# Will this change to a Trainium2 kernel pass its check?

The kernel runs 3 model parts in a row (fnetb, mingru, cerebras) on the 8 cores of one Trainium2 chip. It is written with Tile and Bass and kept as a source tree under src/, which a build step joins into one file. The check builds it, runs it in the instruction-level simulator with the race detector on, and compares the outputs with a reference. The source before the change passes.

## The change

~~~diff
--- a/src/cerebras/finish.py
+++ b/src/cerebras/finish.py
@@ -13,7 +13,7 @@
     for r in range(8):
         ins = c.PE.matmul(out, lhsT=mem["ident"][:], rhs=mem["parts"][:, r, :], start=False, stop=r == 7)
     wait(c.DVE, c.pe, c.pe.by(ins))
-    v = c.dve.by(c.DVE.tensor_tensor(mem["y_own"][:], out, mem["x_own"][:, 0:192], op=A.add))
+    v = c.dve.by(c.DVE.tensor_tensor(mem["y_own"][:], out, mem["x_own"][:], op=A.add))
     wait(c.POOL, c.dve, v)
     c.links.to_root(2, lambda r: mem["all_y"][:, r, :], mem["y_own"][:])
     c.holds(c.pe, *c.names("parts", "ident", "ones", "end_bias"), c.bank[4])
--- a/src/cerebras/intake.py
+++ b/src/cerebras/intake.py
@@ -1,4 +1,3 @@
-from concourse import bass
 from src.common import norm
 from src.common.flip import gained
 from src.common.tick import wait
@@ -6,12 +5,10 @@
 def normalize(core, arrived):
     c, x = core, core.mem["row_in"]
     pieces = [x[:, 0:384], x[:, 384:768]]
-    v = norm.stats(c, pieces, EPS, True, [(c.pool, arrived)] * 2)
+    v = norm.stats(c, pieces, EPS, True, [(c.pool, arrived)] * 2, of="_in")
     wait(c.ACT, c.pool, arrived)
-    counts = norm.scale(c, pieces, True, v)
-    offset = (c.DVE.partition_id() % 4) * 192
-    c.dve.by(c.DVE.tensor_copy(c.mem["x_slice"][:], x[:, bass.ds(offset, 192)]))
-    c.holds(c.dve, x, c.mem["x_slice"])
+    counts = norm.scale(c, pieces, True, v, of="_in")
+    c.holds(c.dve, x)
     c.holds(c.act, x)
     return counts
 def flip(core, counts):
@@ -22,7 +19,7 @@
     for h in (0, 1):
         for i in range(3):
             at = 128 * (3 * h + i)
-            ins = c.PE.matmul(c.bank[h][:, 64 * i : 64 * i + 64], lhsT=mem["rows"][:, at : at + 128], rhs=mem["pick"][:], start=True, stop=True)
+            ins = c.PE.matmul(c.bank[h][:, 64 * i : 64 * i + 64], lhsT=mem["rows_in"][:, at : at + 128], rhs=mem["ident"][0:64, 0:64], start=True, stop=True)
         flipped.append(c.pe.by(ins))
     for h, eng, tick in ((0, c.DVE, c.dve), (1, c.ACT, c.act)):
         wait(eng, c.pe, flipped[h])
@@ -31,6 +28,6 @@
                 ins = gained(c, h, mem["h_t"][:, j, :], c.bank[h][:, 64 * i : 64 * i + 64], c.columns.col(GAIN, j), c.columns.col(BIAS, j))
         tick.by(ins)
         c.holds(tick, mem["h_t"], c.bank[h], mem["cols"])
-    c.holds(c.pe, *c.names("rows", "pick"), c.bank[0], c.bank[1])
+    c.holds(c.pe, *c.names("rows_in", "ident"), c.bank[0], c.bank[1])
     return [c.dve.now, c.act.now]
 
--- a/src/cerebras/out.py
+++ b/src/cerebras/out.py
@@ -1,7 +1,9 @@
+from src.common.arena import BF
 from src.common.tick import wait
 def project(core):
     c, mem, out = core, core.mem, core.bank[0][:, 0:192]
     w = c.stream.use("co")
+    wait(c.PE, c.pool, c.sliced)
     c.PE.matmul(out, lhsT=mem["ident"][:], rhs=mem["x_slice"][:], start=True, stop=False)
     c.PE.matmul(out, lhsT=mem["ones"][:], rhs=mem["o_bias"][:], start=False, stop=False)
     wait(c.PE, *c.links.mix.now)
@@ -14,13 +16,14 @@
     c.holds(c.pe, *c.names("ident", "x_slice", "ones", "o_bias", "all_mix"), c.bank[0])
     return v
 def exchange(core, summed):
-    c, mem, x = core, core.mem, core.mem["x_own"]
+    c, mem, x = core, core.mem, core.mem["x_sent"]
     out = c.bank[0][:, 0:192]
     wait(c.DVE, c.pe, summed)
-    c.DVE.tensor_copy(x[:, 0:192], out)
-    v = c.dve.by(c.DVE.bn_stats(x[:, 192:198], out))
+    c.DVE.tensor_copy(x[:, 0:96].bitcast(BF), out)
+    v = c.dve.by(c.DVE.bn_stats(x[:, 96:102], out))
+    c.dve.by(c.DVE.tensor_copy(mem["x_own"][:], out))
     wait(c.POOL, c.dve, v)
     c.links.gather(c.links.x, mem["all_x"][:], x[:])
-    c.holds(c.dve, x, c.bank[0])
+    c.holds(c.dve, x, mem["x_own"], c.bank[0])
     c.holds(c.pool, x, mem["all_x"])
 
--- a/src/cerebras/plan.py
+++ b/src/cerebras/plan.py
@@ -1,14 +1,15 @@
 from src.common.arena import BF, F32
 TENSORS = {
     "v_bias": ("const", 5440, (1, 384), BF), "o_bias": ("const", 6208, (1, 192), BF), "ones32": ("const", 6592, (128, 1), F32),
-    "pick": ("const", 6624, (128, 64), BF), "parity": ("const", 6752, (128, 192), BF),
+    "parity": ("const", 6624, (128, 192), BF),
     "flipped_keys": ("keys", 0, (128, 192, 128), BF), "values": ("values", 0, (128, 96, 256), BF),
-    "row_in": ("act", 16896, (128, 768), BF), "all_mix": ("act", 25728, (128, 8, 192), BF), "parts": ("act", 25728, (128, 8, 192), BF),
-    "all_x": ("act", 6144, (128, 8, 198), F32), "h_t": ("act", 3072, (128, 12, 64), BF), "q_t": ("act", 4608, (128, 192), BF),
-    "k_t": ("act", 4992, (128, 192), BF), "qk": ("act", 5376, (128, 192), F32), "new_v": ("act", 23040, (64, 384), BF),
-    "spread": ("act", 23808, (64, 3, 64), BF), "scores": ("act", 0, (128, 192), F32), "weights": ("act", 768, (64, 384), F32),
-    "twice": ("act", 24192, (64, 3, 2, 128), BF), "weights_t": ("act", 37728, (128, 2, 192), BF), "mix_t": ("act", 38496, (128, 192), BF),
-    "x_own": ("act", 28800, (128, 198), F32), "end_bias": ("act", 30368, (1, 192), BF),
+    "row_in": ("act", 16896, (64, 768), BF), "rows_in": ("act", 23040, (64, 768), BF), "stat_in": ("act", 39584, (64, 8), F32),
+    "raw_in": ("act", 39616, (64, 12), F32), "all_mix": ("act", 25728, (128, 8, 192), BF), "parts": ("act", 25728, (128, 8, 192), BF),
+    "all_x": ("act", 6144, (128, 8, 102), F32), "x_sent": ("act", 29600, (128, 102), F32), "h_t": ("act", 3072, (128, 12, 64), BF), "q_t": ("act", 4608, (128, 192), BF),
+    "k_t": ("act", 4992, (128, 192), BF), "qk": ("act", 5376, (128, 192), F32), "new_v": ("act", 24576, (64, 384), BF),
+    "spread": ("act", 25344, (64, 3, 64), BF), "scores": ("act", 0, (128, 192), F32), "weights": ("act", 768, (64, 384), F32),
+    "twice": ("act", 23040, (64, 3, 2, 128), BF), "weights_t": ("act", 37728, (128, 2, 192), BF), "mix_t": ("act", 38496, (128, 192), BF),
+    "x_own": ("act", 28800, (128, 192), F32), "end_bias": ("act", 30368, (1, 192), BF),
     "x_slice": ("act", 30752, (128, 192), BF), "peak": ("act", 31136, (64, 16), F32), "y_own": ("act", 31200, (128, 192), BF),
     "wide_rows": ("act", 31584, (128, 1536), BF), "h2_t": ("act", 0, (128, 12, 128), BF), "hidden3": ("act", 3072, (128, 6, 128), BF),
     "partial": ("act", 34656, (128, 1536), BF), "all_y": ("act", 0, (128, 8, 192), BF),
--- a/src/cerebras/prepare.py
+++ b/src/cerebras/prepare.py
@@ -1,17 +1,14 @@
-from concourse import bass
 from src.common import consts
 from src.common.tick import wait
 def load(core):
     consts.put(core, core.late, core.ACT, [("v_bias", consts.row(core, "cerebras_b_v")), ("o_bias", consts.row(core, "cerebras_b_o"))])
 def build(core):
     c, V, mem = core, core.DVE, core.mem
-    half = V.partition_id() % 2
     V.memset(mem["ones32"][:], 1.0)
-    c.dve.by(V.tensor_copy(mem["pick"][:], mem["ident"][:, bass.ds(half * 64, 64)]))
     v = c.dve.by(V.memset(mem["parity"][:], 0.0))
     wait(V, c.dve, v)
     on = mem["parity"][:].rearrange("p (q f) -> p q f", f=2)
     V.memset(on[0:64, :, 0], 1.0)
     c.dve.by(V.memset(on[64:128, :, 1], 1.0))
-    c.holds(c.dve, *c.names("ones32", "pick", "parity", "ident"))
+    c.holds(c.dve, *c.names("ones32", "parity"))
 
--- a/src/cerebras/widen.py
+++ b/src/cerebras/widen.py
@@ -1,4 +1,5 @@
 from src.common import norm
+from src.common.arena import BF
 from src.common.flip import gained
 from src.common.tick import wait
 from src.cerebras.config import EPS, MLP_BIAS, MLP_GAIN
@@ -6,14 +7,14 @@
     c, mem, x, rows = core, core.mem, core.mem["all_x"], core.mem["wide_rows"]
     for eng in (c.DVE, c.ACT):
         wait(eng, *c.links.x.now)
-    v = norm.aggregate(c, x[:, :, 192:198], EPS, True)
+    v = norm.aggregate(c, x[:, :, 96:102], EPS, True)
     wait(c.ACT, c.dve, v)
     wait(c.DVE, c.dve, v)
     ready = [None] * 4
     for i in (0, 1):
         for j, scale, tick in ((2 + i, norm.on_act, c.act), (i, norm.on_dve, c.dve)):
             to = rows[:, 384 * j : 384 * j + 384].rearrange("p (r d) -> p r d", r=2)
-            ready[j] = (tick, scale(c, to, x[:, 2 * j : 2 * j + 2, 0:192], True))
+            ready[j] = (tick, scale(c, to, x[:, 2 * j : 2 * j + 2, 0:96].bitcast(BF), True))
     for tick in (c.dve, c.act):
         c.holds(tick, x, rows, mem["stat"])
     return ready
--- a/src/common/core.py
+++ b/src/common/core.py
@@ -10,7 +10,7 @@
         self.PE, self.ACT, self.DVE, self.POOL, self.SP = nc.tensor, nc.scalar, nc.vector, nc.gpsimd, nc.sync
         self.pe, self.act, self.dve, self.pool = (Tick(tc, n) for n in ("pe", "act", "dve", "pool"))
         self.first, self.small, self.late = (Tick(tc, n) for n in ("first", "small", "late"))
-        self.cached = [Tick(tc, f"cached{i}") for i in range(4)]
+        self.cached = [Tick(tc, f"cached{i}") for i in range(6)]
         self.table = [Tick(tc, f"table{i}") for i in range(5)]
         self.mem = Arena(nc)
         self.bank = self.mem.banks
--- a/src/common/exchange.py
+++ b/src/common/exchange.py
@@ -13,7 +13,8 @@
         self.core = core
         self.sent, self.lent, self.cast, self.read = (tick(n) for n in ("sent", "lent", "cast", "read"))
         self.pair, self.shared = ([tick(f"{n}{e}") for e in range(4)] for n in ("pair", "shared"))
-        self.ends, self.rows, self.mix, self.x, self.parts = (tick(n) for n in ("ends_in", "rows_in", "mix_in", "x_in", "parts_in"))
+        self.ends, self.mix, self.x, self.parts = (tick(n) for n in ("ends_in", "mix_in", "x_in", "parts_in"))
+        self.rows, self.slices = tick("rows_in"), tick("slices_in")
         self.hello = tick("hello")
         self.root = [tick(f"root{i}") for i in range(3)]
         self.reads = dict.fromkeys(range(8), 0)
@@ -51,10 +52,10 @@
         to = route(arm, rank)
         self.core.POOL.remote_dma(theirs, mine, arrived.sem, self.read.sem, **to)
         return engines(to)
-    def fan_out(self, theirs, mine):
-        G = self.core.POOL
-        send = lambda arm, rank: sum(self.transfer(arm, r, self.rows, theirs, mine) for r in (7, 6, 5, 4, 3, 2, 1, 0)) if rank == 0 else 0
-        return self.arms(send, lambda rank: G.wait_ge(self.rows.sem, 16 if rank < 4 else 8))
+    def fan_out(self, arrived, theirs, mine):
+        G, transfer = self.core.POOL, self.transfer
+        send = lambda arm, rank: sum(transfer(arm, r, arrived, theirs, mine(r)) for r in range(8)) if rank == 0 else 0
+        return self.arms(send, lambda rank: G.wait_ge(arrived.sem, 16 if rank < 4 else 8))
     def to_root(self, i, theirs, mine):
         G, arrived = self.core.POOL, self.root[i]
         send = lambda arm, rank: self.transfer(arm, 0, arrived, theirs(rank), mine)
--- a/src/common/norm.py
+++ b/src/common/norm.py
@@ -5,8 +5,8 @@
 IDENTITY = mybir.ActivationFunctionType.Identity
 def halves(core):
     return [core.bank[h][:, 0:384] for h in (0, 1)]
-def stats(core, pieces, eps, centred, ready=(), keep=None):
-    c, raw = core, core.mem["raw"]
+def stats(core, pieces, eps, centred, ready=(), keep=None, of=""):
+    c, raw = core, core.mem["raw" + of]
     for i in (0, 1):
         if ready:
             wait(c.DVE, *ready[i])
@@ -21,9 +21,9 @@
         c.kept = a
     wait(c.DVE, c.dve, v)
     c.holds(c.dve, raw)
-    return aggregate(c, raw[:], eps, centred)
-def aggregate(core, raw, eps, centred):
-    c, st = core, core.mem["stat"]
+    return aggregate(c, raw[:], eps, centred, of)
+def aggregate(core, raw, eps, centred, of=""):
+    c, st = core, core.mem["stat" + of]
     v = c.dve.by(c.DVE.bn_aggr(st[:, 0:2], raw))
     wait(c.DVE, c.dve, v)
     if not centred:
@@ -35,21 +35,21 @@
         v = c.dve.by(c.DVE.tensor_scalar(st[:, 3:4], st[:, 0:1], st[:, 2:3], -1.0, op0=A.mult, op1=A.mult))
     c.holds(c.dve, st)
     return v
-def on_dve(core, out, piece, centred):
-    c, st = core, core.mem["stat"]
+def on_dve(core, out, piece, centred, of=""):
+    c, st = core, core.mem["stat" + of]
     if centred:
         return c.dve.by(c.DVE.tensor_scalar(out, piece, st[:, 0:1], st[:, 2:3], op0=A.subtract, op1=A.mult))
     return c.dve.by(c.DVE.tensor_scalar(out, piece, st[:, 2:3], None, op0=A.mult))
-def on_act(core, out, piece, centred):
-    c, st = core, core.mem["stat"]
+def on_act(core, out, piece, centred, of=""):
+    c, st = core, core.mem["stat" + of]
     return c.act.by(c.ACT.activation(out, piece, IDENTITY, bias=st[:, 3:4] if centred else 0.0, scale=st[:, 2:3]))
-def scale(core, pieces, centred, counted):
-    c, st, rows = core, core.mem["stat"], core.mem["rows"]
+def scale(core, pieces, centred, counted, of=""):
+    c, st, rows = core, core.mem["stat" + of], core.mem["rows" + of]
     wait(c.ACT, c.dve, counted)
     wait(c.DVE, c.dve, counted)
     wait(c.DVE, c.act, c.kept)
-    a = on_act(c, rows[:, 384:768], pieces[1], centred)
-    d = on_dve(c, rows[:, 0:384], pieces[0], centred)
+    a = on_act(c, rows[:, 384:768], pieces[1], centred, of)
+    d = on_dve(c, rows[:, 0:384], pieces[0], centred, of)
     c.holds(c.dve, st, rows)
     c.holds(c.act, st, rows)
     return d, a
--- a/src/common/stream.py
+++ b/src/common/stream.py
@@ -1,6 +1,6 @@
 from src.common.arena import REGION
 from src.common.tick import Tick, wait, waits
-UNIT, UNITS, SEMS, DEPTH = 1536, REGION["ring"][1] // 1536, 24, 6
+UNIT, UNITS, SEMS, DEPTH = 1536, REGION["ring"][1] // 1536, 24, 5
 class Load:
     def __init__(self, name, source, shape, units, at):
         self.name, self.source, self.shape, self.units, self.at = name, source, shape, units, at
@@ -32,7 +32,7 @@
                     return
                 self.hold()
                 waits(c.SP, c.free[row[4]])
-                tick = c.cached[len(self.flying) % 4]
+                tick = c.cached[len(self.flying) % len(c.cached)]
                 self.flying.append((tick, tick.by(c.SP.dma_start(out=row[3], in_=row[1]), 16)))
                 c.holds(tick, row[2])
             elif not self.ring_load(row):
--- a/src/mingru/carry.py
+++ b/src/mingru/carry.py
@@ -1,4 +1,5 @@
 from concourse import bass, mybir
+from src.common import ring
 from src.common.tick import wait
 A = mybir.AluOpType
 def in_order(core, tile, width):
@@ -17,22 +18,40 @@
     return v
 def exchange(core, v):
     c, mem = core, core.mem
+    bank = ring.take(c, 7)
+    wait(c.PE, c.dve, v)
+    w = c.pe.by(c.PE.transpose(bank[0:12, 0:128], mem["step"][:], mem["ident32"][:]))
+    wait(c.DVE, c.pe, w)
+    v = c.dve.by(c.DVE.tensor_copy(mem["step_t"][:], bank[0:12, 0:128]))
+    ring.done(c, 7, c.dve)
     wait(c.POOL, c.dve, v)
-    c.links.gather(c.links.ends, mem["steps"][:], mem["step"][:])
-    c.holds(c.pool, mem["step"])
-def combine(core):
-    c, V, steps, out = core, core.DVE, core.mem["steps"], core.mem["carries"]
+    c.links.gather(c.links.ends, mem["steps_t"][:], mem["step_t"][:])
+    c.holds(c.pe, *c.names("step", "ident32"), bank)
+    c.holds(c.dve, mem["step_t"])
+    c.holds(c.pool, mem["step_t"])
+def receive(core):
+    c, mem = core, core.mem
+    bank = ring.take(c, 7)
+    wait(c.PE, *c.links.ends.now)
+    for r in range(8):
+        ins = c.PE.transpose(bank[:, 12 * r : 12 * r + 12], mem["steps_t"][:, r, :], mem["ident32"][0:12, 0:12])
+    c.holds(c.pe, mem["steps_t"], mem["ident32"], bank)
+    return c.pe.by(ins)
+def combine(core, received):
+    c, V, out = core, core.DVE, core.mem["carries"]
+    steps = c.bank[7][:, 0:96].rearrange("p (r k) -> p r k", r=8)
     both = lambda g, at: steps[:, 2 * g : 2 * g + 2, at : at + 6]
     slot = lambda g: out[:, g, :].rearrange("p (h c) -> p h c", h=2)
     pid = V.partition_id()
     V.memset(out[:, 0, :], 0.0)
-    wait(V, *c.links.ends.now)
+    wait(V, c.pe, received)
     v = c.dve.by(V.tensor_copy(slot(1), both(0, 6)))
     for g in (1, 2):
         wait(V, c.dve, v)
         v = c.dve.by(V.tensor_tensor(slot(g + 1), slot(g), both(g, 0), op=A.mult))
         wait(V, c.dve, v)
         v = c.dve.by(V.tensor_tensor(slot(g + 1), slot(g + 1), both(g, 6), op=A.add))
+    ring.done(c, 7, c.dve)
     wait(V, c.dve, v)
     entering = out[:].rearrange("p g c -> p (g c)")[:, bass.ds(pid * 6, 6)]
     first, second = in_order(c, c.mem["carry"], 6)
@@ -41,6 +60,6 @@
     v = c.dve.by(V.tensor_tensor(second, entering, ends[:, 0:6], op=A.mult))
     wait(V, c.dve, v)
     v = c.dve.by(V.tensor_tensor(second, second, ends[:, 6:12], op=A.add))
-    c.holds(c.dve, steps, out, *c.names("carry", "last"))
+    c.holds(c.dve, out, *c.names("carry", "last"))
     return v
 
--- a/src/mingru/gates.py
+++ b/src/mingru/gates.py
@@ -7,7 +7,7 @@
 A, SIGMOID = mybir.AluOpType, mybir.ActivationFunctionType.Sigmoid
 def weight(core, name, f):
     return lambda k: core.stream.by_name[f"{name}{k // 2}"].tensor[:, k % 2, 128 * f : 128 * f + 128]
-def forget_and_feed(core, xt):
+def forget_and_feed(core, xt, between):
     c, mem = core, core.mem
     for k in range(3):
         c.stream.use(f"gf{k}")
@@ -28,6 +28,7 @@
         fed = c.dve.by(c.DVE.scalar_tensor_tensor(feed, bank[:, 256:512], c.columns.col(U_BIAS, f), drop, op0=A.add, op1=A.mult))
         ring.done(c, i, c.dve)
         scanned.append(scan.local(c, f, decay, feed, fed))
+        between(f)
     c.stream.free(*(f"g{n}{k}" for n in "fu" for k in range(3)))
     c.holds(c.pe, xt, *c.bank[5:8])
     c.holds(c.act, *c.names("decay", "drop", "forget_bias"), *c.bank[5:8])
--- a/src/mingru/plan.py
+++ b/src/mingru/plan.py
@@ -5,8 +5,8 @@
     "decay": ("values", LATER + 12288, (128, 2, 256), F32), "drop": ("values", LATER + 14336, (128, 2, 256), F32),
     "feed": ("values", LATER + 16384, (128, 2, 256), F32), "side": ("values", LATER + 18432, (128, 6, 256), BF),
     "trail": ("values", LATER + 21504, (128, 2, 256), BF), "last": ("values", LATER + 22528, (128, 2, 12), F32),
-    "step": ("values", LATER + 22624, (128, 12), F32), "steps": ("values", LATER + 22688, (128, 8, 12), F32),
-    "carries": ("values", LATER + 23072, (128, 4, 12), F32), "carry": ("values", LATER + 23264, (128, 2, 6), F32), "opened": ("act", 3072, (128, 2, 512), BF),
+    "step": ("values", LATER + 22624, (128, 12), F32), "carries": ("values", LATER + 23072, (128, 4, 12), F32),
+    "carry": ("values", LATER + 23264, (128, 2, 6), F32), "step_t": ("act", 35680, (12, 128), F32), "steps_t": ("act", 31584, (12, 8, 128), F32), "opened": ("act", 3072, (128, 2, 512), BF),
     "forget_bias": ("const", 5376, (128, 12), F32), "out_bias": ("const", 3840, (1, 768), BF),
 }
 def pairs(ins, name):
--- a/src/plan.py
+++ b/src/plan.py
@@ -13,9 +13,9 @@
     ins, values = core.ins, core.mem["values"]
     keys = lambda first, last: cerebras.keys(ins, first, last)
     early, later = (lambda a, b: cerebras.values(ins, values, a, b, "values, first half")), (lambda a, b: cerebras.values(ins, values, a, b, "values, second half"))
-    rows = fnetb.tables(ins) + fnetb.up(ins) + keys(0, 2) + fnetb.down(ins) + early(0, 4)
-    rows += mingru.gates(ins) + early(4, 8) + mingru.sides(ins) + keys(2, 8)
-    rows += mingru.up(ins) + keys(8, 10) + mingru.down(ins) + keys(10, 16) + later(8, 12)
-    rows += cerebras.heads(ins) + later(12, 16) + cerebras.dense(ins)
+    gates = mingru.gates(ins)
+    rows = fnetb.tables(ins) + fnetb.up(ins) + keys(0, 2) + fnetb.down(ins) + keys(2, 8) + gates[:4] + early(0, 8)
+    rows += gates[4:] + mingru.sides(ins) + mingru.up(ins) + mingru.down(ins) + keys(8, 16) + later(8, 16)
+    rows += cerebras.heads(ins) + cerebras.dense(ins)
     core.stream.list(rows)
 
--- a/src/schedule.py
+++ b/src/schedule.py
@@ -71,7 +71,7 @@
     return sums.share(c, e, xt, flip(c, xt, norm.scale(c, pieces, centred, v), gain, bias))
 def gates_part(c, gather):
     mem = c.mem
-    c.keys.flip("aaa")
+    c.keys.flip("aaaaaa")
     summed = sums.receive(c, 1)
     c.stream.pump()
     v = norm.stats(c, norm.halves(c), fnetb.EPS, True, summed)
@@ -79,7 +79,7 @@
     v = finish.mean_square(c, kept, mingru.EPS)
     pieces = [mem["keep"][:, 384 * h : 384 * h + 384] for h in (0, 1)]
     wait(c.ACT, c.dve, kept[1])
-    c.keys.flip("aaaaaa")
+    c.keys.flip("aaaaaaaaaaaa")
     scaled = norm.scale(c, pieces, False, v)
     ready = sums.share(c, 1, mem["xt1"], flip(c, mem["xt1"], scaled, mingru.GAIN))
     c.links.to_root(0, lambda r: gather[128 * r : 128 * r + 128, :], mem["keep"][:])
@@ -90,12 +90,13 @@
     waits(c.PE, ready[0])
     begun = sides.begin(c, mem["xt1"])
     waits(c.PE, ready[1])
-    carry.exchange(c, carry.join(c, gates.forget_and_feed(c, mem["xt1"])))
+    joined = carry.join(c, gates.forget_and_feed(c, mem["xt1"], lambda f: None))
     sided = sides.end(c, mem["xt1"], begun)
+    carry.exchange(c, joined)
     c.stream.pump()
+    c.keys.flip("aaaaaaaa")
+    counts = trail.trail(c, carry.combine(c, carry.receive(c)), sided)
     c.keys.flip("aaaa")
-    counts = trail.trail(c, carry.combine(c), sided)
-    c.keys.flip("aaaaa")
     c.stream.pump()
     product = lambda s: out.product(c, s, "go", 6, lambda f: (c.dve, counts[s, f]), "out_bias")
     sums.send(c, 2, product(1))
@@ -117,8 +118,10 @@
     a, d = sums.copy(c, 0, c.mem["keep"], [n for _, n in summed])
     wait(c.POOL, c.act, a)
     wait(c.POOL, c.dve, d)
-    v = c.links.fan_out(c.mem["row_in"][:], c.mem["keep"][:])
-    c.holds(c.pool, *c.names("keep", "row_in"))
+    keep = c.mem["keep"]
+    v = c.links.fan_out(c.links.rows, c.mem["row_in"][:], lambda r: keep[64 * (r % 2) : 64 * (r % 2) + 64, :])
+    c.sliced = c.links.fan_out(c.links.slices, c.mem["x_slice"][:], lambda r: keep[:, 192 * (r % 4) : 192 * (r % 4) + 192])
+    c.holds(c.pool, *c.names("keep", "row_in", "x_slice"))
     return v
 def attention(c, arrived, gather):
     mem = c.mem
@@ -142,4 +145,10 @@
     mixed = mix.cached(c, weights.columns(c, d, a))
     preload.preload(c, F.Gelu_apprx_tanh)
     mix.exchange(c, mixed)
+    first_used_later(c)
+def first_used_later(c):
+    tensors = c.names("x_sent", "x_own", "all_x", "end_bias", "wide_rows", "h2_t", "hidden3", "partial", "parts", "y_own", "all_y")
+    c.POOL.clobber_nop([c.POOL.lower_ap(t[:]) for t in tensors])
+    c.pool.by(c.POOL.nop())
+    c.holds(c.pool, *tensors)
 
~~~

## Review

The change moves tiles in the act region, adds a second fan-out, new PE transposes and a closing clobber. To find out: in which order does src/schedule.py run these parts?

~~~text
$ cat -n src/schedule.py | sed -n '1,80p'
1	from concourse import mybir
2	from src import plan, stores
3	from src.cerebras import dense, finish as last, heads, intake, mix, out as output, prepare, scores, weights, widen
4	from src.cerebras.keys import BANKS, Keys
5	from src.common import consts, norm, preload, sums
6	from src.common.arena import BF
7	from src.common.core import Core
8	from src.common.flip import flip
9	from src.common.tick import wait, waits
10	from src.fnetb import angles, columns, config as fnetb, down, finish, tables, tokens, up
11	from src.mingru import biases, carry, config as mingru, gates, out, sides, trail, up as gated
12	F = mybir.ActivationFunctionType
13	def run(tc, ins, outs):
14	    c = Core(tc, ins, outs)
15	    plan.place(c)
16	    plan.stream(c)
17	    c.turned, c.keys = [], Keys(c)
18	    gathers = [c.nc.dram_tensor(f"gather{i}", [1024, 768], BF) for i in (0, 1)]
19	    with c.section("up to attention"):
20	        fnet_layer(c)
21	        gates_part(c, gathers[0])
22	        gated_part(c)
23	        attention(c, hand_over(c), gathers[1])
24	    stores.store(c, outs[0][:, :], gathers[0][:, :])
25	    stores.store(c, outs[1][:, :], gathers[1][:, :])
26	    with c.section("output and mlp"):
27	        last.load(c)
28	        output.exchange(c, output.project(c))
29	        c.stream.pump()
30	        dense.down(c, dense.up(c, widen.flip(c, widen.normalize(c))))
31	        last.finish(c)
32	    stores.store(c, outs[2][:, :], c.mem["all_y"][:].rearrange("p r d -> p (r d)"))
33	def fnet_layer(c):
34	    tables.load(c)
35	    consts.load(c)
36	    c.columns.load()
37	    c.stream.pump(most=8)
38	    tables.load_rows(c)
39	    biases.load(c)
40	    prepare.load(c)
41	    c.stream.pump()
42	    consts.build(c)
43	    tables.spread_rows(c)
44	    c.links.greet()
45	    preload.prepare(c)
46	    angles.turn(c, 0)
47	    angles.turn(c, 1)
48	    for k in range(8):
49	        if k + 2 < 8:
50	            angles.turn(c, k + 2)
51	        tokens.add(c, k)
52	    ready = tokens.evacuate(c)
53	    sums.send(c, 0, columns.product(c, 1, ready))
54	    columns.product(c, 0, ready)
55	    preload.preload(c, F.Gelu_apprx_tanh)
56	    c.columns.build()
57	    biases.build(c)
58	    c.keys.flip("aa")
59	    summed = sums.receive(c, 0)
60	    c.stream.pump()
61	    xt = c.mem["xt0"]
62	    c.keys.flip("aaaa")
63	    ready = turn_over(c, 0, summed, fnetb.EPS, True, xt, fnetb.GAIN, fnetb.BIAS)
64	    hid = up.up(c, xt, ready)
65	    c.stream.pump()
66	    sums.send(c, 1, down.product(c, 1, xt, hid))
67	    down.product(c, 0, xt, hid)
68	def turn_over(c, e, ready, eps, centred, xt, gain, bias=None, keep=None):
69	    pieces = norm.halves(c)
70	    v = norm.stats(c, pieces, eps, centred, ready, keep)
71	    return sums.share(c, e, xt, flip(c, xt, norm.scale(c, pieces, centred, v), gain, bias))
72	def gates_part(c, gather):
73	    mem = c.mem
74	    c.keys.flip("aaa")
75	    summed = sums.receive(c, 1)
76	    c.stream.pump()
77	    v = norm.stats(c, norm.halves(c), fnetb.EPS, True, summed)
78	    kept = finish.rows(c, v)
79	    v = finish.mean_square(c, kept, mingru.EPS)
80	    pieces = [mem["keep"][:, 384 * h : 384 * h + 384] for h in (0, 1)]
~~~

Lines 13 to 32 show the order fnet_layer, gates_part, gated_part, hand_over, attention, then output.project and exchange. To find out: what do gated_part, hand_over and attention run?

~~~text
$ cat -n src/schedule.py | sed -n '80,146p'
80	    pieces = [mem["keep"][:, 384 * h : 384 * h + 384] for h in (0, 1)]
81	    wait(c.ACT, c.dve, kept[1])
82	    c.keys.flip("aaaaaa")
83	    scaled = norm.scale(c, pieces, False, v)
84	    ready = sums.share(c, 1, mem["xt1"], flip(c, mem["xt1"], scaled, mingru.GAIN))
85	    c.links.to_root(0, lambda r: gather[128 * r : 128 * r + 128, :], mem["keep"][:])
86	    c.holds(c.pool, mem["keep"], gather)
87	    c.holds(c.dve, mem["keep"])
88	    c.holds(c.act, mem["keep"])
89	    preload.preload(c, F.Sigmoid)
90	    waits(c.PE, ready[0])
91	    begun = sides.begin(c, mem["xt1"])
92	    waits(c.PE, ready[1])
93	    carry.exchange(c, carry.join(c, gates.forget_and_feed(c, mem["xt1"])))
94	    sided = sides.end(c, mem["xt1"], begun)
95	    c.stream.pump()
96	    c.keys.flip("aaaa")
97	    counts = trail.trail(c, carry.combine(c), sided)
98	    c.keys.flip("aaaaa")
99	    c.stream.pump()
100	    product = lambda s: out.product(c, s, "go", 6, lambda f: (c.dve, counts[s, f]), "out_bias")
101	    sums.send(c, 2, product(1))
102	    product(0)
103	def gated_part(c):
104	    mem = c.mem
105	    c.keys.flip("aaa")
106	    summed = sums.receive(c, 2)
107	    c.stream.pump()
108	    c.keys.flip("aaaa")
109	    ready = turn_over(c, 2, summed, mingru.EPS, False, mem["xt0"], mingru.MLP_GAIN, keep=mem["keep"])
110	    counts = gated.up(c, mem["xt0"], ready)
111	    c.stream.pump()
112	    product = lambda s: out.product(c, s, "md", 8, lambda f: (c.dve, counts[f // 2, s]))
113	    sums.send(c, 3, product(1))
114	    product(0)
115	def hand_over(c):
116	    summed = sums.receive(c, 3)
117	    a, d = sums.copy(c, 0, c.mem["keep"], [n for _, n in summed])
118	    wait(c.POOL, c.act, a)
119	    wait(c.POOL, c.dve, d)
120	    v = c.links.fan_out(c.mem["row_in"][:], c.mem["keep"][:])
121	    c.holds(c.pool, *c.names("keep", "row_in"))
122	    return v
123	def attention(c, arrived, gather):
124	    mem = c.mem
125	    prepare.build(c)
126	    c.links.to_root(1, lambda r: gather[128 * r : 128 * r + 128, :], mem["keep"][:])
127	    c.holds(c.pool, mem["keep"], gather)
128	    c.stream.pump()
129	    while c.keys.n < BANKS:
130	        c.keys.flip("ad"[c.keys.n % 2])
131	        c.stream.pump()
132	    ready = intake.flip(c, intake.normalize(c, arrived))
133	    q, k = heads.query_and_key(c, ready)
134	    v = heads.value(c)
135	    preload.preload(c, F.Exp)
136	    multiplied = scores.multiply(c, q, k)
137	    scored = scores.cached(c, c.keys, q)
138	    new = scores.new(c, multiplied)
139	    c.stream.pump()
140	    d, a, spread = weights.rows(c, scored, new)
141	    mix.new(c, spread, v)
142	    mixed = mix.cached(c, weights.columns(c, d, a))
143	    preload.preload(c, F.Gelu_apprx_tanh)
144	    mix.exchange(c, mixed)
~~~

To find out: how do holds, section and names act in src/common/core.py, on which the closing clobber depends?

~~~text
$ cat -n src/common/core.py | sed -n '1,80p'
1	from src.common.arena import Arena
2	from src.common.columns import Columns
3	from src.common.exchange import Links
4	from src.common.stream import Stream
5	from src.common.tick import Tick
6	class Core:
7	    def __init__(self, tc, ins, outs):
8	        self.tc, self.nc, self.ins, self.outs = tc, tc.nc, ins, outs
9	        nc = tc.nc
10	        self.PE, self.ACT, self.DVE, self.POOL, self.SP = nc.tensor, nc.scalar, nc.vector, nc.gpsimd, nc.sync
11	        self.pe, self.act, self.dve, self.pool = (Tick(tc, n) for n in ("pe", "act", "dve", "pool"))
12	        self.first, self.small, self.late = (Tick(tc, n) for n in ("first", "small", "late"))
13	        self.cached = [Tick(tc, f"cached{i}") for i in range(4)]
14	        self.table = [Tick(tc, f"table{i}") for i in range(5)]
15	        self.mem = Arena(nc)
16	        self.bank = self.mem.banks
17	        self.columns = Columns(self)
18	        self.stream = Stream(self)
19	        self.links = Links(self)
20	        self.listed = [self.pe, self.act, self.dve, self.pool, self.first, self.small, self.late, *self.cached]
21	        self.listed += self.table + self.stream.landed
22	        self.together = [self.first, self.small, self.late, *self.table]
23	        self.free = {}
24	        self.evacuated = [[] for _ in range(8)]
25	        self.kept = 0
26	        self.held = {}
27	    def section(self, name):
28	        return Section(self, name)
29	    def holds(self, tick, *tensors):
30	        assert tick.n > tick.base, tick.name
31	        self.held.update({(id(t), tick.name): (tick, tick.n, t) for t in tensors})
32	    def names(self, *names):
33	        return [self.mem[n] for n in names]
34	class Section:
35	    def __init__(self, core, name):
36	        self.core, self.name = core, name
37	    def __enter__(self):
38	        c = self.core
39	        for t in c.listed:
40	            t.base, t.seen = t.n, {}
41	        self.done, c.held = {}, {}
42	        self.ctx = c.tc.tile_critical(name=self.name, done=self.done)
43	        return self.ctx.__enter__()
44	    def __exit__(self, *error):
45	        c = self.core
46	        for tick, n, t in c.held.values():
47	            n = tick.n if tick in c.together else n
48	            self.done.setdefault((tick.sem, n - tick.base), []).append(t[:])
49	        for t in c.listed:
50	            if t.n > t.base:
51	                self.done.setdefault((t.sem, t.n - t.base), [])
52	        return self.ctx.__exit__(*error)
~~~

Section in src/common/core.py opens a tile_critical with done, and the change ends the first one with a clobber_nop. To find out: do the docs say what clobber_nop does?

~~~text
$ grep -rnE 'clobber|tile_critical' docs
(library or docs, not printed)
~~~

DEPTH falls from 6 to 5 and the cached ticks rise to 6. To find out: how do pump, hold and the flying list order the loads in src/common/stream.py?

~~~text
$ cat -n src/common/stream.py | sed -n '1,80p'
1	from src.common.arena import REGION
2	from src.common.tick import Tick, wait, waits
3	UNIT, UNITS, SEMS, DEPTH = 1536, REGION["ring"][1] // 1536, 24, 6
4	class Load:
5	    def __init__(self, name, source, shape, units, at):
6	        self.name, self.source, self.shape, self.units, self.at = name, source, shape, units, at
7	        self.tensor, self.landed, self.ready, self.freed = None, None, 0, None
8	class Stream:
9	    def __init__(self, core):
10	        self.core, self.landed = core, [Tick(core.tc, f"load{i}") for i in range(SEMS)]
11	        self.rows, self.loads, self.by_name, self.next, self.head, self.issued = [], [], {}, 0, 0, 0
12	        self.flying = []
13	    def list(self, rows):
14	        for row in rows:
15	            if len(row) == 5:
16	                self.rows.append(row)
17	                continue
18	            name, source, shape, units = row
19	            if self.head % UNITS + units > UNITS:
20	                self.head += UNITS - self.head % UNITS
21	            load = Load(name, source, shape, units, self.head)
22	            self.head += units
23	            self.rows.append(load)
24	            self.loads.append(load)
25	            self.by_name[name] = load
26	    def pump(self, most=99):
27	        c = self.core
28	        for _ in range(min(most, len(self.rows) - self.next)):
29	            row = self.rows[self.next]
30	            if isinstance(row, tuple):
31	                if row[4] not in c.free:
32	                    return
33	                self.hold()
34	                waits(c.SP, c.free[row[4]])
35	                tick = c.cached[len(self.flying) % 4]
36	                self.flying.append((tick, tick.by(c.SP.dma_start(out=row[3], in_=row[1]), 16)))
37	                c.holds(tick, row[2])
38	            elif not self.ring_load(row):
39	                return
40	            self.next += 1
41	    def hold(self):
42	        if len(self.flying) >= DEPTH:
43	            wait(self.core.SP, *self.flying[-DEPTH])
44	    def ring_load(self, load):
45	        c, i = self.core, self.issued
46	        over = [x for x in self.loads[:i] if x.at < load.at + load.units - UNITS and x.at + x.units > load.at - UNITS]
47	        if i >= SEMS:
48	            over.append(self.loads[i - SEMS])
49	        if any(x.freed is None for x in over):
50	            return False
51	        self.hold()
52	        load.tensor = c.mem.place(load.name, "ring", load.at % UNITS * UNIT, load.shape)
53	        for x in over:
54	            wait(c.SP, c.pe, x.freed)
55	        load.landed = self.landed[i % SEMS]
56	        load.ready = load.landed.by(c.SP.dma_start(out=load.tensor[:], in_=load.source), 16)
57	        self.flying.append((load.landed, load.ready))
58	        c.holds(load.landed, load.tensor)
59	        self.issued += 1
60	        return True
61	    def use(self, name):
62	        load = self.by_name[name]
63	        assert load.tensor is not None, f"{name} has not been issued: its place is still taken"
64	        wait(self.core.PE, load.landed, load.ready)
65	        return load.tensor
66	    def free(self, *names):
67	        for name in names:
68	            load = self.by_name[name]
69	            load.freed = self.core.pe.n
70	            self.core.holds(self.core.pe, load.tensor)
~~~

Keeping five loads in flight over six cached ticks leaves one load at a time per tick. Line 170 of 02-tile.md calls clobber_nop a named write. To find out: what guards a remote write across two sections, and what does done promise?

~~~text
$ cat -n docs/trainium-docs/programming-models/02-tile.md | sed -n '114,190p'
(library or docs, not printed)
~~~

The reordered rows of the stream meet the flips of keys. To find out: on what does src/cerebras/keys.py wait, and which bank and engine does a flip use?

~~~text
$ cat -n src/cerebras/keys.py | sed -n '1,70p'
1	from src.common import ring
2	from src.common.tick import wait
3	BANKS = 48
4	class Keys:
5	    def __init__(self, core):
6	        self.core, self.n = core, 0
7	    def flip(self, engines):
8	        c = self.core
9	        out = c.mem["flipped_keys"][:]
10	        for letter in engines:
11	            i, part = divmod(self.n, 3)
12	            w, at = c.stream.use(f"key{i}"), 4 + self.n % 4
13	            bank = ring.take(c, at)
14	            for q in (0, 1):
15	                for s in (0, 1):
16	                    to = bank[:, 256 * q : 256 * q + 256].rearrange("p (f s n) -> p s f n", f=2, s=2)[:, s]
17	                    lhsT = w[:, 2 * part + q, 128 * s : 128 * s + 128]
18	                    ins = c.PE.matmul(to, lhsT=lhsT, rhs=c.mem["ident"][:].rearrange("p (f n) -> p f n", f=2), start=True, stop=True)
19	            v = c.pe.by(ins)
20	            c.holds(c.pe, bank, c.mem["ident"], c.stream.by_name[f"key{i}"].tensor)
21	            if part == 2:
22	                c.stream.free(f"key{i}")
23	            eng, tick = (c.ACT, c.act) if letter == "a" else (c.DVE, c.dve)
24	            wait(eng, c.pe, v)
25	            piece = out[:, 4 * self.n : 4 * self.n + 4, :].rearrange("p f s -> p (f s)")
26	            tick.by(eng.copy(piece, bank[:]) if letter == "a" else eng.tensor_copy(piece, bank[:]))
27	            ring.done(c, at, tick)
28	            c.holds(tick, c.mem["flipped_keys"])
29	            self.n += 1
~~~

src/cerebras/keys.py shows that flip n needs key n//3 and takes bank 4+n%4 through src/common/ring.py. To find out: how many ring units does each load take?

~~~text
$ grep -rnE '^def (pairs|keys|values|gates|sides|up|down|heads|dense|tables|quarter|rows|stream)\(|return \[|range\(.*for |f"(g|m|u|d|c|key)|, [0-9]+\) for' src
src/schedule.py:18:    gathers = [c.nc.dram_tensor(f"gather{i}", [1024, 768], BF) for i in (0, 1)]
src/common/sums.py:44:    return [ready, [c.links.shared[e].now]]
src/common/flip.py:30:    return [c.dve.now, c.act.now]
src/common/norm.py:7:    return [core.bank[h][:, 0:384] for h in (0, 1)]
src/common/core.py:13:        self.cached = [Tick(tc, f"cached{i}") for i in range(4)]
src/common/core.py:33:        return [self.mem[n] for n in names]
src/common/exchange.py:15:        self.pair, self.shared = ([tick(f"{n}{e}") for e in range(4)] for n in ("pair", "shared"))
src/fnetb/tokens.py:30:    return [c.act.now, c.dve.now]
src/fnetb/plan.py:10:def tables(ins):
src/fnetb/plan.py:11:    return [(f"{t}_d", ins[f"fnetb_{t}_d"].rearrange("(c p) d -> p c d", p=128), (128, 3, 768), 3) for t in ("cos", "sin")]
src/fnetb/plan.py:12:def up(ins):
src/fnetb/plan.py:14:    return [(f"fup{k}", w[128 * k : 128 * k + 128, :], (128, 1536), 2) for k in range(6)]
src/fnetb/plan.py:15:def down(ins):
src/fnetb/plan.py:17:    return [(f"fdown{k}", w[k], (128, 2, 768), 2) for k in range(6)]
src/fnetb/up.py:8:    fours = [range(f, f + 4) for f in range(0, SPLIT, 4)]
src/fnetb/up.py:12:def up(core, xt, ready):
src/fnetb/up.py:36:    return [c.act.now]
src/fnetb/finish.py:7:def rows(core, counted):
src/plan.py:12:def stream(core):
src/mingru/gates.py:13:        c.stream.use(f"gf{k}")
src/mingru/gates.py:14:        c.stream.use(f"gu{k}")
src/mingru/gates.py:31:    c.stream.free(*(f"g{n}{k}" for n in "fu" for k in range(3)))
src/mingru/sides.py:10:        c.stream.use(f"gy{k}")
src/mingru/sides.py:25:    c.stream.free(*(f"gy{k}" for k in range(3)))
src/mingru/plan.py:12:def pairs(ins, name):
src/mingru/plan.py:14:def gates(ins):
src/mingru/plan.py:15:    w = {n: pairs(ins, f"mingru_w_{n}") for n in "fu"}
src/mingru/plan.py:16:    return [(f"g{n}{k}", w[n][k], (128, 2, 768), 2) for k in range(3) for n in "fu"]
src/mingru/plan.py:17:def sides(ins):
src/mingru/plan.py:18:    return [(f"g{n}{k}", pairs(ins, f"mingru_w_{n}")[k], (128, 2, 768), 2) for n in "yo" for k in range(3)]
src/mingru/plan.py:19:def up(ins):
src/mingru/plan.py:20:    w = {n: ins[f"mingru_w_m{m}"].rearrange("(k c p) d -> k p c d", p=128, c=3) for n, m in (("mg", "gate"), ("mu", "up"))}
src/mingru/plan.py:21:    return [(f"{n}{k}", w[n][k], (128, 3, 1024), 4) for k in range(2) for n in ("mg", "mu")]
src/mingru/plan.py:22:def down(ins):
src/mingru/plan.py:23:    return [(f"md{k}", pairs(ins, "mingru_w_mdown")[k], (128, 2, 768), 2) for k in range(4)]
src/mingru/up.py:17:def up(core, xt, ready):
src/mingru/up.py:19:    w = {n: [c.stream.use(f"{n}{k}") for k in range(2)] for n in ("mg", "mu")}
src/cerebras/intake.py:35:    return [c.dve.now, c.act.now]
src/cerebras/widen.py:37:    return [c.dve.now, c.act.now]
src/cerebras/plan.py:18:def keys(ins, first, last):
(62 lines in all)
~~~

To find out: where is each load used or freed in src/, so that the new row order can be played through against the units of the ring?

~~~text
$ grep -rnE 'stream\.(use|free|by_name)|evacuated|ring\.(take|done)' src
src/common/core.py:24:        self.evacuated = [[] for _ in range(8)]
src/common/columns.py:27:        c.evacuated[7] = [c.dve.now]
src/common/ring.py:3:    waits(core.PE, core.evacuated[i])
src/common/ring.py:6:    core.evacuated[i] = [tick.now]
src/fnetb/down.py:4:    w = [c.stream.use(f"fdown{k}") for k in range(6)]
src/fnetb/down.py:20:        c.stream.free(*(f"fdown{k}" for k in range(6)))
src/fnetb/tokens.py:26:        c.evacuated[4 + j] = [tick.now]
src/fnetb/columns.py:5:    w = [c.stream.use("cos_d"), c.stream.use("sin_d")]
src/fnetb/columns.py:17:        c.stream.free("cos_d", "sin_d")
src/fnetb/up.py:14:    w = [c.stream.use(f"fup{k}") for k in range(6)]
src/fnetb/up.py:18:        bank, at = ring.take(c, i), 0
src/fnetb/up.py:32:        ring.done(c, i, c.act)
src/fnetb/up.py:33:    c.stream.free(*(f"fup{k}" for k in range(6)))
src/mingru/gates.py:9:    return lambda k: core.stream.by_name[f"{name}{k // 2}"].tensor[:, k % 2, 128 * f : 128 * f + 128]
src/mingru/gates.py:13:        c.stream.use(f"gf{k}")
src/mingru/gates.py:14:        c.stream.use(f"gu{k}")
src/mingru/gates.py:18:        bank = ring.take(c, i)
src/mingru/gates.py:29:        ring.done(c, i, c.dve)
src/mingru/gates.py:31:    c.stream.free(*(f"g{n}{k}" for n in "fu" for k in range(3)))
src/mingru/sides.py:10:        c.stream.use(f"gy{k}")
src/mingru/sides.py:11:    bank = ring.take(c, 4)
src/mingru/sides.py:17:    bank = ring.take(c, 5)
src/mingru/sides.py:21:    bank = ring.take(c, 6)
src/mingru/sides.py:25:    c.stream.free(*(f"gy{k}" for k in range(3)))
src/mingru/sides.py:30:        ring.done(c, i, c.act)
src/mingru/up.py:15:        ring.done(c, i, c.dve)
src/mingru/up.py:19:    w = {n: [c.stream.use(f"{n}{k}") for k in range(2)] for n in ("mg", "mu")}
src/mingru/up.py:28:        banks = [ring.take(c, i) for i in used]
src/mingru/up.py:39:    c.stream.free(*(f"{n}{k}" for n in ("mg", "mu") for k in range(2)))
src/mingru/out.py:4:    w = [c.stream.use(f"{name}{k}") for k in range(chunks // 2)]
src/mingru/out.py:15:        c.stream.free(*(f"{name}{k}" for k in range(chunks // 2)))
src/cerebras/dense.py:8:    w = [c.stream.use(f"cu{k}") for k in range(6)]
src/cerebras/dense.py:11:        bank = ring.take(c, 4 + n)
src/cerebras/dense.py:22:        ring.done(c, 4 + n, c.act)
src/cerebras/dense.py:23:    c.stream.free(*(f"cu{k}" for k in range(6)))
src/cerebras/dense.py:29:    w = [c.stream.use(f"cd{k}") for k in range(6)]
src/cerebras/dense.py:46:    c.stream.free(*(f"cd{k}" for k in range(6)))
src/cerebras/scores.py:10:        waits(c.PE, c.evacuated[i])
src/cerebras/heads.py:12:        w = [c.stream.use(f"c{n}{k}") for k in range(3)]
src/cerebras/heads.py:18:        c.stream.free(*(f"c{n}{k}" for k in range(3)))
(49 lines in all)
~~~

Load sizes: gates 2, sides 2, mingru up 4, md 2 units; keys sizes remain open. The keys loads and later ones are in src/cerebras/plan.py, whose function keys begins at line 18. To find out: how many units do key, head and dense loads take?

~~~text
$ cat -n src/cerebras/plan.py | sed -n '16,50p'
16	def two_by_two(source):
17	    return source.rearrange("b h s e -> (b h s e)").rearrange("(q p x) -> p q x", p=128, x=256)
18	def keys(ins, first, last):
19	    source = two_by_two(ins["cerebras_k_past"])
20	    return [(f"key{i}", source[:, 6 * i : 6 * i + 6, :], (128, 6, 256), 2) for i in range(first, last)]
21	def values(ins, tensor, first, last, key):
22	    source = two_by_two(ins["cerebras_v_past"])
23	    return [(f"value{i}", source[:, 6 * i : 6 * i + 6, :], tensor, tensor[:, 6 * i : 6 * i + 6, :], key) for i in range(first, last)]
24	def heads(ins):
25	    fours = lambda name: ins[name].rearrange("(k c p) d -> k p c d", p=128, c=4)
26	    return [(f"c{n}{k}", fours(f"cerebras_w_{n}")[k], (128, 4, 384), 2) for n in "qkv" for k in range(3)]
27	def dense(ins):
28	    up = ins["cerebras_w_up"].rearrange("(k c p) d -> k p c d", p=128, c=2)
29	    down = ins["cerebras_w_down"].rearrange("(k p) d -> k p d", p=128)
30	    rows = [("co", ins["cerebras_w_o"].rearrange("(c p) d -> p c d", p=128), (128, 12, 192), 3)]
31	    return rows + [(f"cu{k}", up[k], (128, 2, 768), 2) for k in range(6)] + [(f"cd{k}", down[k], (128, 1536), 2) for k in range(6)]
~~~

Playing the new rows through the units of the ring and the 24 load semaphores finds every key load issued before its flip. Tiles twice and rows_in now both begin at act 23040. To find out: on what do the writers of twice, spread and weights in src/cerebras/weights.py wait?

~~~text
$ cat -n src/cerebras/weights.py | sed -n '1,70p'
1	from concourse import mybir
2	from src.common import softmax
3	from src.common.tick import wait
4	from src.cerebras.config import SCALE
5	A = mybir.AluOpType
6	COPY = mybir.ActivationFunctionType.Copy
7	def rows(core, scored, new):
8	    c, mem, peak = core, core.mem, core.mem["peak"]
9	    wait(c.PE, c.dve, scored)
10	    for i in range(3):
11	        lhsT = mem["scores"][:].rearrange("p (b h) -> p h b", h=3)[:, i]
12	        ins = c.PE.transpose(c.bank[3][0:64, 128 * i : 128 * i + 128], lhsT, mem["ident32"][:])
13	    v = c.pe.by(ins)
14	    ready = [(c.pe, v), (c.pe, new)]
15	    r, w = softmax.exponentials(c, c.bank[3][0:64, 0:384], c.bank[2][0:64, 0:3], mem["weights"], peak, ready, SCALE)
16	    wait(c.DVE, c.dve, r)
17	    wait(c.ACT, c.dve, r)
18	    out, source = mem["twice"], mem["weights"][:].rearrange("p (i s n) -> p i s n", i=3, s=2)
19	    for i in range(3):
20	        to = out[:, i].rearrange("p s (f n) -> p s f n", f=2)
21	        inp = source[:, i].unsqueeze(2).broadcast_to([64, 2, 2, 64])
22	        if i == 2:
23	            a = c.act.by(c.ACT.activation(to, inp, COPY, scale=peak[:, 6 + i : 7 + i]))
24	        else:
25	            d = c.dve.by(c.DVE.tensor_scalar(to, inp, peak[:, 6 + i : 7 + i], None, op0=A.mult))
26	    wait(c.DVE, c.dve, w)
27	    for i in range(3):
28	        s = c.dve.by(c.DVE.tensor_scalar(mem["spread"][:, i, :], mem["ident"][0:64, 0:64], peak[:, 12 + i : 13 + i], None, op0=A.mult))
29	    c.holds(c.pe, *c.names("scores", "ident32"), c.bank[3])
30	    c.holds(c.act, mem["weights"], peak, out, c.bank[3])
31	    c.holds(c.dve, mem["weights"], peak, out, *c.names("spread", "ident"), c.bank[2], c.bank[3])
32	    return d, a, s
33	def columns(core, d, a):
34	    c, mem = core, core.mem
35	    wait(c.PE, c.dve, d)
36	    wait(c.PE, c.act, a)
37	    for s in (0, 1):
38	        for i in range(3):
39	            to = c.bank[0][:, 192 * s : 192 * s + 192].rearrange("p (b h) -> p h b", h=3)[:, i]
40	            ins = c.PE.matmul(to, lhsT=mem["twice"][:, i, s, :], rhs=mem["ident"][0:64, 0:64], start=True, stop=True)
41	    wait(c.DVE, c.pe, c.pe.by(ins))
42	    mask = mem["parity"][:].unsqueeze(1).broadcast_to([128, 2, 192])
43	    v = c.dve.by(c.DVE.tensor_tensor(mem["weights_t"][:], c.bank[0][:, 0:384].rearrange("p (s f) -> p s f", s=2), mask, op=A.mult))
44	    c.holds(c.pe, *c.names("twice", "ident"), c.bank[0])
45	    c.holds(c.dve, *c.names("weights_t", "parity"), c.bank[0])
46	    return v
~~~

Value new_v moves to 24576 and h_t comes from both halves of rows_in. To find out: on what does the PE wait in src/cerebras/heads.py, and who writes new_v?

~~~text
$ cat -n src/cerebras/heads.py | sed -n '1,50p'
1	from concourse import mybir
2	from src.common.tick import wait, waits
3	from src.cerebras.config import K_BIAS, Q_BIAS
4	A = mybir.AluOpType
5	IDENTITY = mybir.ActivationFunctionType.Identity
6	def of_head(ap, i):
7	    return ap.rearrange("p (b h) -> p h b", h=3)[:, i]
8	def query_and_key(core, ready):
9	    c, mem, counts = core, core.mem, {}
10	    waits(c.PE, ready)
11	    for bank, n in ((2, "q"), (3, "k")):
12	        w = [c.stream.use(f"c{n}{k}") for k in range(3)]
13	        for i in range(3):
14	            for k in range(12):
15	                lhsT = w[k // 4][:, k % 4, 128 * i : 128 * i + 128]
16	                ins = c.PE.matmul(c.bank[bank][:, 64 * i : 64 * i + 64], lhsT=lhsT, rhs=mem["h_t"][:, k, :], start=k == 0, stop=k == 11)
17	        counts[n] = c.pe.by(ins)
18	        c.stream.free(*(f"c{n}{k}" for k in range(3)))
19	    wait(c.ACT, c.pe, counts["q"])
20	    wait(c.DVE, c.pe, counts["k"])
21	    for i in range(3):
22	        at = slice(64 * i, 64 * i + 64)
23	        a = c.ACT.activation(of_head(mem["q_t"][:], i), c.bank[2][:, at], IDENTITY, bias=c.columns.col(Q_BIAS, i), scale=1.0)
24	        d = c.DVE.tensor_scalar(of_head(mem["k_t"][:], i), c.bank[3][:, at], c.columns.col(K_BIAS, i), None, op0=A.add)
25	    c.act.by(a)
26	    c.dve.by(d)
27	    c.holds(c.pe, mem["h_t"], c.bank[2], c.bank[3])
28	    c.holds(c.act, mem["q_t"], mem["cols"], c.bank[2])
29	    c.holds(c.dve, mem["k_t"], mem["cols"], c.bank[3])
30	    return c.act.n, c.dve.n
31	def value(core):
32	    c, mem, out = core, core.mem, core.bank[0][0:64, 0:384]
33	    w = [c.stream.use(f"cv{k}") for k in range(3)]
34	    wait(c.PE, *c.late.now)
35	    c.PE.matmul(out, lhsT=mem["ones"][:, 0:64], rhs=mem["v_bias"][:], start=True, stop=False)
36	    for k in range(12):
37	        ins = c.PE.matmul(out, lhsT=mem["h_t"][:, k, :], rhs=w[k // 4][:, k % 4, :], start=False, stop=k == 11)
38	    v = c.pe.by(ins)
39	    c.stream.free(*(f"cv{k}" for k in range(3)))
40	    wait(c.ACT, c.pe, v)
41	    c.act.by(c.ACT.copy(mem["new_v"][:], out))
42	    c.holds(c.pe, *c.names("h_t", "ones", "v_bias"), c.bank[0])
43	    c.holds(c.act, mem["new_v"], c.bank[0])
44	    return c.act.n
~~~

Line 10 of heads.py makes PE wait for h_t, and twice follows scored. Whether the encoder takes 12 partitions stays open, as does what the detector makes of clobber_nop. To find out: does the changed kernel pass the check?

## Verdict

1. Memory. rows_in (act 23040 to 24576) shares bytes with twice. heads.py line 10 makes PE wait for h_t, made from rows_in; twice follows scored (weights.py line 9). new_v ends at 25344, spread at 25728, where all_mix begins. steps_t and step_t (31584 to 36192) meet wide_rows and partial, which the second section uses.
2. Fan-outs. Rows and slices have separate semaphores; POOL waits for both, and pool holds x_slice, so Tile orders project's read. Halves r%2 and slices r%4 match the old selections.
3. Stream. Depth 5 over six ticks leaves one load per tick in flight. Played through the units of the ring and 24 load semaphores, keys 2 to 7 are issued before flips 6 to 23, keys 8 to 14 before flip 24; key 15 follows once go0 is freed. No cycle appears.
4. Carry. Bank 7 is taken through ring.take, PE waits for step and for ends, DVE for the transposes.
5. The risk that weighs most: clobber_nop names parts, on the bytes of all_mix, while peers may write there. 02-tile.md uses it as an annotation, so it likely touches nothing. Open: this point, the encoding of 12 partitions, the bitcast of a strided view. Likely all hold.

Forecast: passes.

## The check

~~~text
tile_stack_fnetb_mingru_cerebras.py: 52 modules, 1634 lines
Relative error of output 0 in the simulator: 3.646e-03
Relative error of output 1 in the simulator: 6.318e-03
Relative error of output 2 in the simulator: 7.431e-03
1 passed
~~~

## What the pass rests on

The check passed with relative errors up to 7.431e-03, but a pass does not show why. The wait chosen is the arrival wait of the second fan-out, on the slices semaphore. To find out: is the read of x_slice in project ordered behind the root's write by this wait, or by something else as well?

The POOL wait on the slices semaphore in fan_out guards x_slice, which the root's remote DMA writes on each core. The first matmul of project reads x_slice before PE waits for mix, and Tile orders that read behind the pool count. Without the arrival wait, that count says nothing of the transfer on the seven other cores; the root still waits for its read semaphore. The write then has no order with the PE read, and the race detector should report a RaceCondition on x_slice, although the bytes likely arrive long before.

~~~diff
--- a/src/common/exchange.py
+++ b/src/common/exchange.py
@@ -55,7 +55,7 @@
     def fan_out(self, arrived, theirs, mine):
         G, transfer = self.core.POOL, self.transfer
         send = lambda arm, rank: sum(transfer(arm, r, arrived, theirs, mine(r)) for r in range(8)) if rank == 0 else 0
-        return self.arms(send, lambda rank: G.wait_ge(arrived.sem, 16 if rank < 4 else 8))
+        return self.arms(send, lambda rank: G.wait_ge(arrived.sem, 16 if rank < 4 else 8) if arrived is self.rows else None)
     def to_root(self, i, theirs, mine):
         G, arrived = self.core.POOL, self.root[i]
         send = lambda arm, rank: self.transfer(arm, 0, arrived, theirs(rank), mine)
~~~

Data race: the detector should report a RaceCondition between the remote DMA into x_slice and the PE matmul that reads it, on a core other than the root.

~~~text
tile_stack_fnetb_mingru_cerebras.py: 52 modules, 1634 lines
E   concourse.bass_interp.WorkerRaceCondition: Worker process crashed during simulation: 2 (exit code 1), 3 (exit code 1), 4 (exit code 1), 5 (exit code 1), 6 (exit code 1), 7 (exit code 1), 8 (exit code 1)
E   Worker 3 raised bass_rust.RaceCondition: Multi-core race on timed_kernel/x_slice_169: prior op issued by core 0, current op issued by core 2 (detected on core 2)
E   READ(timed_kernel/x_slice_169) without proper synchronization with prior op WRITE(timed_kernel/x_slice_169) that updates slices_in to 16, but this READ only waited on slices_in >= 0.
E   Prior Instruction I-5045 :  PL RemoteDMAHostgenTriggerAnt out=[dt.bfloat16@timed_kernel/x_slice_169_set:[[192, 128], [1, 192]]] in=[dt.bfloat16@timed_kernel/keep_105_set+384:[[768, 128], [1, 192]]] local_sem_update=SyncUpdate(sync_type='semaphore', id=146, ant_name='read', update_mode='sem-add-imm', update_value=16, update_reg=None) dma_engine_masks=[65535] alu_ops=[0] n_srcs=[1] n_dsts=[1] dst_core_ids=[6] dst_routing_ids=[0] dst_write_sems=[160] dst_write_sem_names=['slices_in'] src_core_ids=[256] src_read_sems=[256] src_read_sem_names=['']  layer=timed_kernel
E   Current Instruction I-6645 :  PE Matmult wait:S[pe]>=127 out=[dt.float32@bank0_set:[[512, 128], [1, 192]]] in=[dt.bfloat16@timed_kernel/x_slice_169_set:[[192, 128], [1, 192]], dt.bfloat16@timed_kernel/ident_95_set:[[128, 128], [1, 128]]] start_tensor_calc=True stop_tensor_calc=False tile_size=(128, 128) tile_position=(0, 0)  layer=timed_kernel
E   Prior WRITE AP: PhysicalAccessPattern(ap=[[192, 128], [1, 192]], offset=0, dtype=dt.bfloat16, dynamic_ap_info=None, memref='timed_kernel/x_slice_169', memsetref='timed_kernel/x_slice_169_set', shape_register=None, bass_ap=None)
E   Current READ AP: PhysicalAccessPattern(ap=[[192, 128], [1, 192]], offset=0, dtype=dt.bfloat16, dynamic_ap_info=None, memref='timed_kernel/x_slice_169', memsetref='timed_kernel/x_slice_169_set', shape_register=None, bass_ap=None)
E   Shadow view of prior WRITE:897
E   Shadow view of current READ:897
E   Prior Instruction Traceback:
E     File "test_sim_stack_fnetb_mingru_cerebras.py", line 1161, in test_tile_stack_fnetb_mingru_cerebras
E       _rtest()
E     File "test_sim_stack_fnetb_mingru_cerebras.py", line 867, in test_tile_stack_fnetb_mingru_cerebras
E       _ret = tile_stack_fnetb_mingru_cerebras_kernel(tc, ins, outs)
E     File "src/main.py:17, in tile_stack_fnetb_mingru_cerebras_kernel
E       schedule__run(tc, ins, outs)
E     File "src/schedule.py:23, in schedule__run
E       schedule__attention(c, schedule__hand_over(c), gathers[1])
E     File "src/schedule.py:123, in schedule__hand_over
E       c.sliced = c.links.fan_out(c.links.slices, c.mem["x_slice"][:], lambda r: keep[:, 192 * (r % 4) : 192 * (r % 4) + 192])
E     File "src/common/exchange.py:58, in fan_out
E       return self.arms(send, lambda rank: G.wait_ge(arrived.sem, 16 if rank < 4 else 8) if arrived is self.rows else None)
E     File "src/common/exchange.py:43, in arms
E       sent = send(arm, rank)
E     File "src/common/exchange.py:57, in <lambda>
E       send = lambda arm, rank: sum(transfer(arm, r, arrived, theirs, mine(r)) for r in range(8)) if rank == 0 else 0
E     File "src/common/exchange.py:57, in <genexpr>
E       send = lambda arm, rank: sum(transfer(arm, r, arrived, theirs, mine(r)) for r in range(8)) if rank == 0 else 0
E     File "src/common/exchange.py:53, in transfer
E       self.core.POOL.remote_dma(theirs, mine, arrived.sem, self.read.sem, **to)
E   Current Instruction Traceback:
E     File "test_sim_stack_fnetb_mingru_cerebras.py", line 1161, in test_tile_stack_fnetb_mingru_cerebras
E       _rtest()
E     File "test_sim_stack_fnetb_mingru_cerebras.py", line 867, in test_tile_stack_fnetb_mingru_cerebras
E       _ret = tile_stack_fnetb_mingru_cerebras_kernel(tc, ins, outs)
E     File "src/main.py:17, in tile_stack_fnetb_mingru_cerebras_kernel
E       schedule__run(tc, ins, outs)
E     File "src/schedule.py:28, in schedule__run
E       cerebras_out__exchange(c, cerebras_out__project(c))
E     File "src/cerebras/out.py:7, in cerebras_out__project
E       c.PE.matmul(out, lhsT=mem["ident"][:], rhs=mem["x_slice"][:], start=True, stop=False)
E   caused by RuntimeError: in instruction I-6645: OpDebugInfo(OpDebugInfoData { op_name: None, tensorizer_id: None, filename: Some("tile_stack_fnetb_mingru_cerebras.py"), lineno: Some(761), bass_funcname: Some("cerebras_out__project"), kernel_name: Some("test_tile_stack_fnetb_mingru_cerebras:timed_kernel"), 
E   (The other workers' errors are in this exception's `raised`, and on stderr.)
1 failed
~~~

## Why

In the changed kernel the root's remote DMAs write x_slice on each core. fan_out in src/common/exchange.py makes POOL wait on slices_in, for 16 on ranks 0 to 3 and for 8 on the others, and hand_over then lists x_slice under the pool count. With that wait removed for slices only, the race detector reported a RaceCondition on core 2: the matmul at line 7 of src/cerebras/out.py read x_slice, written by core 0, having waited only for slices_in >= 0. The runs do not isolate the moved tiles, the new load order, the transposes in bank 7 or the clobber_nop. In these versions, the tiles filled by fan_out held where it made POOL wait for their arrival semaphore; x_slice raced where that wait was gone.

Read before the verdict: src/schedule.py:1-80, src/schedule.py:80-146, src/common/core.py:1-80, src/common/stream.py:1-80, docs/trainium-docs/programming-models/02-tile.md:114-190, src/cerebras/keys.py:1-70, src/cerebras/plan.py:16-50, src/cerebras/weights.py:1-70, src/cerebras/heads.py:1-50.
